# Will this change to a Trainium2 kernel pass its check?

The kernel runs 3 model parts in a row (unet, rnnt, qwen05) on the 8 cores of one Trainium2 chip. It is written with Tile and Bass and kept as a source tree under src/, which a build step joins into one file. The check builds it, runs it in the instruction-level simulator with the race detector on, and compares the outputs with a reference. The source before the change passes.

## The change

~~~diff
--- a/src/common/arena.py
+++ b/src/common/arena.py
@@ -27,6 +27,7 @@
     "zeros": (162, 164),
     "unet more": (164, 165.5),
     "angles": (205, 207.5),
+    "unet out": (205, 206.25),
     "qwen slots": (162, 190),
 }
 class Arena:
--- a/src/rnnt/layer.py
+++ b/src/rnnt/layer.py
@@ -10,8 +10,8 @@
     return first.ahead(k, p, cf.AHEAD)
 def prepare(k, p):
     first.prepare(k, p)
-def steps(k, p, y, yrows, during):
-    lstm.run(k, p, y, yrows)
+def steps(k, p, y, yrows, yout, during):
+    lstm.run(k, p, y, yrows, yout)
     during("steps")
 def mlp(k, p):
     parts = {}
--- a/src/rnnt/lstm.py
+++ b/src/rnnt/lstm.py
@@ -40,7 +40,7 @@
                 rhs = rhs.rearrange("p (n e s) -> p e n s", e=2, s=16)[:, parity]
             mm = add(k, out, p.w_in[:, t, m * 128 : m * 128 + 128], rhs)
     return mm
-def run(k, p, x, xrows):
+def run(k, p, x, xrows, copy):
     nc, v, a, psum = k.nc, k.nc.vector, k.nc.scalar, k.arena.over(*cf.BANKS)
     work = [*p.sig, *p.cand, *p.out, p.cell]
     dve = [*work, *p.fc, *p.ig, p.trail, p.xb, xrows, p.bias]
@@ -63,6 +63,8 @@
                             done.append(s.pe.up(last))
                 ready.append(done)
             states = []
+            if n == cf.STEPS - 1:
+                s.finished(s.dve, s.dve.up(v.tensor_copy(copy[:], xrows[:])), copy)
             for g, tiles in enumerate(cf.GROUPS):
                 count, ps = len(tiles), gates(k, g, n)
                 sig, cand, out, fc, ig = (x[g][:] for x in (p.sig, p.cand, p.out, p.fc, p.ig))
--- a/src/schedule.py
+++ b/src/schedule.py
@@ -19,25 +19,26 @@
     send = k.stream.send
     def in_unet(stage):
         if stage == "conv1":
-            send(unet_load.second(k, u) + rnnt_load.w_in(k, r, 0, 3) + qwen_load.vectors(k, q) + rnnt_load.first(k, r))
+            send(unet_load.second(k, u) + rnnt_load.w_in(k, r, 0, 3))
             qwen_tables.fixed(k, q)
         elif stage == "norm2":
             qwen_tables.vectors(k, q)
             qwen_tables.angles(k, q)
             rnnt_layer.prepare(k, r)
-        elif stage == "ahead":
-            send(rnnt_load.third(k, r))
         elif stage == "conv2":
             send(rnnt_load.w_in(k, r, 3, 5) + qwen_load.mixed(k, w[0], 0, 0))
         elif stage == "heads":
-            send(unet_load.fourth(k, u) + rnnt_load.second(k, r) + qwen_load.up(k, w[0], 0)[:1])
+            send(unet_load.fourth(k, u) + rnnt_load.second(k, r) + rnnt_load.third(k, r))
     def in_rnnt(stage):
         if stage == "steps":
+            unet_layer.send(k, u)
+            send(rnnt_load.fourth(k, r) + qwen_load.projections(k, w[0], 0))
             k.store(0, u.slots, range(6))
-            send(rnnt_load.fourth(k, r) + qwen_load.projections(k, w[0], 0) + qwen_load.mixed(k, w[0], 0, 1))
     def in_qwen(i, stage):
         if stage == "start":
             fill.run(k, k.arena.pairs[2], r.w_in, qwen_config.FILL)
+        elif i == 0 and stage == "project a":
+            send(qwen_load.up(k, w[0], 0)[:1] + qwen_load.mixed(k, w[0], 0, 1))
         elif i == 0 and stage == "project b":
             send(qwen_load.up(k, w[0], 0)[1:] + qwen_load.down(k, w[0], 0))
         elif i == 0 and stage == "up a":
@@ -50,12 +51,12 @@
         elif i == 1 and stage == "project b":
             send(qwen_load.down(k, w[1], 1))
     with tc.manual_schedule(), k.x.open(u.shared + q.shared):
-        send(unet_load.first(k, u))
+        send(unet_load.first(k, u) + qwen_load.vectors(k, q) + rnnt_load.first(k, r))
         k.stream.beside(unet_load.third(k, u))
         k.table("Silu")
         unet_layer.run(k, u, in_unet, lambda: (rnnt_layer.ahead(k, r), [r.w_back, r.state0, *k.arena.over(4)]))
         k.table("Sigmoid")
-        rnnt_layer.steps(k, r, u.y, u.yrows, in_rnnt)
+        rnnt_layer.steps(k, r, u.y, u.yrows, u.yout, in_rnnt)
         k.table("Exp")
         rnnt_layer.mlp(k, r)
         qwen_norm.first(k, q, r.yrows, r)
--- a/src/unet/layer.py
+++ b/src/unet/layer.py
@@ -17,8 +17,7 @@
     heads.run(k, p)
     during("heads")
     leave.residual(k, p)
-    gaps = ahead()
-    during("ahead")
-    leave.run(k, p, *gaps)
+    leave.run(k, p, *ahead())
+def send(k, p):
     leave.send(k, p)
 
--- a/src/unet/leave.py
+++ b/src/unet/leave.py
@@ -28,5 +28,5 @@
         s.dve.wait(s.pe, s.pe.up(turn.blocks(k, banks(1), [p.y[:, m, :] for m in range(5)], 128)))
         s.dve.up(nc.vector.tensor_copy(p.yrows[:], turn.view(banks(1), n, cf.C)))
 def send(k, p):
-    k.x.gather([(cf.ROWS, p.slots[:], p.yrows[:])], "R t c -> S t R c", hold=True)
+    k.x.gather([(cf.ROWS, p.slots[:], p.yout[:])], "R t c -> S t R c", hold=True)
 
--- a/src/unet/plan.py
+++ b/src/unet/plan.py
@@ -7,6 +7,7 @@
         self.wv, self.bv = put("u_wv", [128, 5, 192], BF16), put("u_bv", [128, 192], BF16)
         self.wo = put("u_wo", [128, 5, 640], BF16)
         self.y, self.yrows = put("u_y", [128, 5, 96], BF16), put("u_yrows", [96, 640], BF16)
+        self.yout = k.arena.region("unet out")("u_yout", [96, 640], BF16)
         put = k.arena.region("unet convs")
         self.w1, self.w2 = put("u_w1", [128, 3, 5, 80], BF16), put("u_w2", [128, 3, 5, 80], BF16)
         second = put("u_h1", [80, 768], BF16)
~~~

## Review

Nothing has been printed yet besides the diff, which adds the region "unet out" and moves several sends. Which steps, in which order, does src/schedule.py hold before the change?

~~~text
$ cat -n src/schedule.py | sed -n '1,80p'
1	from src.common import fill
2	from src.common.kernel import Kernel
3	from src.qwen05 import config as qwen_config
4	from src.qwen05 import layer as qwen_layer
5	from src.qwen05 import load as qwen_load
6	from src.qwen05 import norm as qwen_norm
7	from src.qwen05 import plan as qwen_plan
8	from src.qwen05 import tables as qwen_tables
9	from src.rnnt import layer as rnnt_layer
10	from src.rnnt import load as rnnt_load
11	from src.rnnt import plan as rnnt_plan
12	from src.unet import layer as unet_layer
13	from src.unet import load as unet_load
14	from src.unet import plan as unet_plan
15	def run(tc, ins, outs):
16	    k = Kernel(tc, ins, outs)
17	    u, r, q = unet_plan.Plan(k), rnnt_plan.Plan(k), qwen_plan.Plan(k)
18	    w = [qwen_plan.Weights(k, i) for i in range(2)]
19	    send = k.stream.send
20	    def in_unet(stage):
21	        if stage == "conv1":
22	            send(unet_load.second(k, u) + rnnt_load.w_in(k, r, 0, 3) + qwen_load.vectors(k, q) + rnnt_load.first(k, r))
23	            qwen_tables.fixed(k, q)
24	        elif stage == "norm2":
25	            qwen_tables.vectors(k, q)
26	            qwen_tables.angles(k, q)
27	            rnnt_layer.prepare(k, r)
28	        elif stage == "ahead":
29	            send(rnnt_load.third(k, r))
30	        elif stage == "conv2":
31	            send(rnnt_load.w_in(k, r, 3, 5) + qwen_load.mixed(k, w[0], 0, 0))
32	        elif stage == "heads":
33	            send(unet_load.fourth(k, u) + rnnt_load.second(k, r) + qwen_load.up(k, w[0], 0)[:1])
34	    def in_rnnt(stage):
35	        if stage == "steps":
36	            k.store(0, u.slots, range(6))
37	            send(rnnt_load.fourth(k, r) + qwen_load.projections(k, w[0], 0) + qwen_load.mixed(k, w[0], 0, 1))
38	    def in_qwen(i, stage):
39	        if stage == "start":
40	            fill.run(k, k.arena.pairs[2], r.w_in, qwen_config.FILL)
41	        elif i == 0 and stage == "project b":
42	            send(qwen_load.up(k, w[0], 0)[1:] + qwen_load.down(k, w[0], 0))
43	        elif i == 0 and stage == "up a":
44	            k.rows(1, q.out1)
45	            send(qwen_load.projections(k, w[1], 1) + qwen_load.mixed(k, w[1], 1, 0) + qwen_load.mixed(k, w[1], 1, 1))
46	        elif i == 0 and stage == "up b":
47	            send(qwen_load.up(k, w[1], 1)[:1])
48	        elif i == 1 and stage == "project a":
49	            send(qwen_load.up(k, w[1], 1)[1:])
50	        elif i == 1 and stage == "project b":
51	            send(qwen_load.down(k, w[1], 1))
52	    with tc.manual_schedule(), k.x.open(u.shared + q.shared):
53	        send(unet_load.first(k, u))
54	        k.stream.beside(unet_load.third(k, u))
55	        k.table("Silu")
56	        unet_layer.run(k, u, in_unet, lambda: (rnnt_layer.ahead(k, r), [r.w_back, r.state0, *k.arena.over(4)]))
57	        k.table("Sigmoid")
58	        rnnt_layer.steps(k, r, u.y, u.yrows, in_rnnt)
59	        k.table("Exp")
60	        rnnt_layer.mlp(k, r)
61	        qwen_norm.first(k, q, r.yrows, r)
62	        qwen_layer.run(k, q, w, in_qwen)
63	        for h in q.halves:
64	            k.store(2, h.slots, h.tiles)
~~~

src/schedule.py lines 15 to 64 showed its run before the change, with the plans built at lines 17 and 18 and the sends by stage. Which regions does src/common/arena.py define, and how does it place and guard tiles in them?

~~~text
$ cat -n src/common/arena.py | sed -n '1,80p'
1	from concourse import mybir
2	F32, BF16 = mybir.dt.float32, mybir.dt.bfloat16
3	BYTES = {F32: 4, BF16: 2}
4	BANK = 512
5	KB = 1024
6	SIZE = 207 * KB + 512
7	REGIONS = {
8	    "consts": (0, 1.75),
9	    "tables": (1.75, 12.5),
10	    "unet weights": (12.5, 27.5),
11	    "rnnt rows": (12.5, 15.25),
12	    "qwen first": (15.25, 22.5),
13	    "rnnt weights": (27.5, 109),
14	    "unet gathers": (54, 62),
15	    "unet convs": (62, 68.5),
16	    "qwen weights 1": (27.5, 70.5),
17	    "qwen half 0": (70.75, 97.75),
18	    "qwen shared": (97.75, 109),
19	    "qwen half 1": (109, 141.5),
20	    "unet work": (109, 145.5),
21	    "rnnt work": (109, 141.5),
22	    "rnnt vectors": (145.5, 151.5),
23	    "rnnt state": (165.5, 166.25),
24	    "rnnt out": (22.5, 27.5),
25	    "unet slots": (151.75, 161.75),
26	    "qwen weights 0": (162, 205),
27	    "zeros": (162, 164),
28	    "unet more": (164, 165.5),
29	    "angles": (205, 207.5),
30	    "qwen slots": (162, 190),
31	}
32	class Arena:
33	    def __init__(self, tc):
34	        self.nc = tc.nc
35	        self.slab = self.nc.alloc_sbuf_tensor("arena", [128, SIZE], mybir.dt.uint8)
36	        self.base = self.nc.sbuf_base - SIZE
37	        sizes = {0: 2, 2: 1, 3: 1, 4: 2, 6: 2}
38	        self.psum = {n: self.nc.alloc_psum_tensor(f"banks{n}", [128, count, BANK], F32) for n, count in sizes.items()}
39	        self.pairs = {n // 2: self.psum[n] for n in (0, 4, 6)}
40	    def banks(self, n):
41	        return self.psum[n][:, 0, :] if n in self.psum else self.psum[n - 1][:, 1, :]
42	    def over(self, *banks):
43	        return [t for n, t in self.psum.items() if not banks or {n, n + t.shape[1] - 1} & set(banks)]
44	    def region(self, name):
45	        return Region(self, *(int(kb * KB) for kb in REGIONS[name]))
46	class Region:
47	    def __init__(self, arena, at, end):
48	        self.arena, self.at, self.end = arena, at, end
49	    def __call__(self, name, shape, dtype):
50	        size = BYTES[dtype]
51	        for n in shape[1:]:
52	            size *= n
53	        at, self.at = self.at, self.at + -(-size // 32) * 32
54	        assert at % 32 == 0 and self.at <= self.end, (name, self.at / KB, self.end / KB)
55	        return self.arena.nc.alloc_sbuf_tensor_at(name, list(shape), dtype, offset=self.arena.base + at)
~~~

The diff places u_yout in src/unet/plan.py. Which tiles does that plan place, and in which regions?

~~~text
$ cat -n src/unet/plan.py | sed -n '1,60p'
1	from src.common.arena import BF16, F32
2	from src.unet import config as cf
3	class Plan:
4	    def __init__(self, k):
5	        put = k.arena.region("unet weights")
6	        self.wqk, self.wk2, self.wq2 = (put(f"u_w{n}", [128, 5, 128], BF16) for n in ("qk", "k2", "q2"))
7	        self.wv, self.bv = put("u_wv", [128, 5, 192], BF16), put("u_bv", [128, 192], BF16)
8	        self.wo = put("u_wo", [128, 5, 640], BF16)
9	        self.y, self.yrows = put("u_y", [128, 5, 96], BF16), put("u_yrows", [96, 640], BF16)
10	        put = k.arena.region("unet convs")
11	        self.w1, self.w2 = put("u_w1", [128, 3, 5, 80], BF16), put("u_w2", [128, 3, 5, 80], BF16)
12	        second = put("u_h1", [80, 768], BF16)
13	        put = k.arena.region("unet work")
14	        self.xs = put("u_xs", [128, 6, 80], BF16)
15	        self.rows = put("u_rows", [len(cf.GAINS), 80], BF16)
16	        self.qrows = put("u_qrows", [3, 128], BF16)
17	        self.cols, self.qcols = put("u_cols", [80, 10], F32), put("u_qcols", [128, 3], F32)
18	        self.bq8, self.pend = put("u_bq8", [128, 2], F32), put("u_pend", [80, 1], F32)
19	        self.stats, self.w = put("u_stats", [80, 2, 6], F32), put("u_w", [80, 8], F32)
20	        self.x = put("u_x", [80, 768], F32)
21	        self.h = [put("u_h0", [80, 768], BF16), second]
22	        gathers = (put, k.arena.region("unet gathers"))
23	        self.every = [[place(f"u_every{n}{t}", [128, 768], BF16) for t in range(5)] for n, place in enumerate(gathers)]
24	        self.res = put("u_res", [80, 8, 96], F32)
25	        self.mine = put("u_mine", [128, 5, 96], BF16)
26	        self.q, self.k = put("u_q", [64, 768], BF16), put("u_k", [64, 768], BF16)
27	        self.q2, self.k2, self.v = put("u_q2", [128, 96], BF16), put("u_k2", [128, 768], BF16), put("u_v", [128, 6, 192], BF16)
28	        self.p = [place(f"u_p{i}", [128, 768], BF16) for i, place in enumerate((put, put, k.arena.region("unet more")))]
29	        self.pt = [put(f"u_pt{i}", [128, 768], BF16) for i in range(2)]
30	        self.soft = put("u_soft", [128, 8, 4], F32)
31	        self.mix, self.last = [put(f"u_mix{t}", [128, 64], BF16) for t in range(6)], put("u_last", [96, 128], BF16)
32	        self.mixes, self.mixt = put("u_mixes", [96, 8, 64], BF16), put("u_mixt", [128, 5, 96], BF16)
33	        self.resid = put("u_resid", [128, 5, 96], F32)
34	        self.zeros = k.arena.region("zeros")("u_zeros", [128, 512], F32)
35	        k.nc.vector.memset(self.zeros[:], 0.0)
36	        self.slots = k.arena.region("unet slots")("u_slots", [96, 8, 640], BF16)
37	        self.resid_d = k.nc.dram_tensor("u_resid_d", [640, 96], F32)
38	        self.col = {n: self.cols[:, i : i + 1] for i, n in enumerate(cf.GAINS)}
39	        self.norm = [self.stats, self.w, self.cols]
40	        self.shared = [*self.every[0], *self.every[1], self.resid_d, self.mixes, self.slots]
~~~

src/common/arena.py lines 29 and 44 to 55 place tiles by fixed offsets, so u_yout at 205 KB lies in the region "angles"; src/unet/plan.py uses no such region. Which tiles does the qwen plan put in "angles"?

~~~text
$ cat -n src/qwen05/plan.py | sed -n '1,80p'
1	from src.common.arena import BF16, F32
2	from src.qwen05 import config as cf
3	class Weights:
4	    def __init__(self, k, i):
5	        put = k.arena.region(f"qwen weights {i}")
6	        self.layer = i
7	        self.q, self.k, self.v = (put(f"q{i}_w{n}", [128, 7, 128], BF16) for n in "qkv")
8	        self.o = put(f"q{i}_wo", [128, 7, cf.C], BF16)
9	        self.gate, self.up = put(f"q{i}_wg", [128, 7, cf.HID], BF16), put(f"q{i}_wu", [128, 7, cf.HID], BF16)
10	        self.down = put(f"q{i}_wd", [128, 5, cf.C], BF16)
11	class Half:
12	    def __init__(self, k, put, first, shared, slots, g):
13	        self.g, self.tiles, self.lane = g, (2 * g, 2 * g + 1), cf.LANES * g
14	        name = lambda n: f"q{'ab'[g]}_{n}"
15	        [self.bank], at = k.arena.over(cf.X), 2 * cf.ROWS * g
16	        self.span, self.rows = slice(at, at + 2 * cf.ROWS), [slice(at + cf.ROWS * b, at + cf.ROWS * (b + 1)) for b in range(2)]
17	        self.both, self.x = k.arena.banks(cf.X)[self.span, 0 : cf.WIDE], [k.arena.banks(cf.X)[x, 0 : cf.WIDE] for x in self.rows]
18	        self.h, self.cols = put(name("h"), [cf.ROWS, cf.C], BF16), put(name("cols"), [128, cf.KT, cf.ROWS], BF16)
19	        self.sq, self.norm = put(name("sq"), [128, cf.WIDE], BF16), put(name("norm"), [128, 4], F32)
20	        self.ht = first(name("ht"), [128, 8, cf.KT, cf.ROWS], BF16)
21	        self.raw = [put(name(f"raw{i}"), [128, cf.HALF], BF16) for i in range(2)]
22	        self.t1 = [put(name(f"t1{i}"), [128, cf.HALF], BF16) for i in range(2)]
23	        self.t2 = [put(name(f"t2{i}"), [128, cf.HALF], BF16) for i in range(2)]
24	        self.q, self.k = put(name("q"), [128, cf.HALF], BF16), put(name("k"), [128, cf.HALF], BF16)
25	        self.vt, self.v = put(name("vt"), [128, cf.HALF], BF16), put(name("v"), [128, 2, 128], BF16)
26	        self.soft = put(name("soft"), [128, 4, 4], F32)
27	        self.mix = [put(name(f"mix{t}"), [128, 128], BF16) for t in range(2)]
28	        self.mixes, self.mixt = shared(name("mixes"), [cf.ROWS, 8, 128], BF16), put(name("mixt"), [128, 7, cf.ROWS], BF16)
29	        self.hid = put(name("hid"), [128, 5, cf.HALF], BF16)
30	        self.part = [put(name(f"part{t}"), [128, cf.C], BF16) for t in range(2)]
31	        self.parts = [shared(name(f"parts{t}"), [128, cf.C], BF16) for t in range(2)]
32	        self.slots = slots(name("slots"), [cf.ROWS, 8, cf.C], BF16)
33	        self.shared = [self.ht, self.mixes, *self.parts, self.slots]
34	class Plan:
35	    def __init__(self, k):
36	        put = k.arena.region("tables")
37	        self.mask, self.perm = put("q_mask", [128, 128], BF16), put("q_perm", [128, 128], BF16)
38	        self.same, self.fold = put("q_same", [128, 16], F32), put("q_fold", [128, 2, cf.ROWS], BF16)
39	        self.cos, self.sin = put("q_cos", [128, cf.T], BF16), put("q_sin", [128, cf.T], BF16)
40	        self.bv = put("q_bv", [128, 2, 128], BF16)
41	        self.rows, self.cols = put("q_rows", [4 + 4 * cf.KT, 128], BF16), put("q_cols", [128, 4 + 4 * cf.KT], F32)
42	        self.gains = self.cols[:, 4:].rearrange("p (n t) -> p n t", t=cf.KT)
43	        put = k.arena.region("angles")
44	        self.angles = [put(f"q_angle{i}", [128, 4, 32], BF16) for i in range(2)]
45	        self.angles4 = [put(f"q_angle4{i}", [128, 4, 4, 32], BF16) for i in range(2)]
46	        places = [k.arena.region(f"qwen half {g}") for g in range(2)]
47	        put = places[1]
48	        self.p = [put(f"q_p{i}", [128, 512], BF16) for i in range(4)]
49	        self.pt = [put(f"q_pt{i}", [128, 512], BF16) for i in range(2)]
50	        self.sg = [put(f"q_sg{i}", [128, cf.HALF], F32) for i in range(2)]
51	        others = [k.arena.region(f"qwen {name}") for name in ("first", "shared", "slots")]
52	        out = k.arena.region("rnnt out")
53	        self.halves = [Half(k, place, *others, g) for g, place in enumerate(places)]
54	        self.out1 = [out(f"q_out1{t}", [128, cf.FIRST], BF16) for t in range(4)]
55	        self.shared = [*self.out1, *(t for h in self.halves for t in h.shared)]
~~~

The arena lines showed that u_yout and the region "angles" share 205 to 206.25 KB. What does src/qwen05/tables.py write and read, and with which waits?

~~~text
$ cat -n src/qwen05/tables.py | sed -n '1,80p'
1	from concourse import mybir
2	from src.common import columns
3	from src.common import order
4	from src.common.arena import BF16
5	from src.qwen05 import config as cf
6	ALU = mybir.AluOpType
7	def fixed(k, p):
8	    g = k.nc.gpsimd
9	    with order.section(k, pool=[p.mask, p.perm, p.fold, k.c.ident, k.c.ident32, p.same]) as s:
10	        s.pool.up(g.memset(p.mask[:], 0.0))
11	        for b in range(4):
12	            s.pool.up(g.tensor_copy(p.perm[:, b * 32 : b * 32 + 32], k.c.ident[:, (b ^ 1) * 32 : (b ^ 1) * 32 + 32]))
13	        s.pool.up(g.memset(p.fold[:], 0.0))
14	        s.pool.up(g.tensor_copy(p.same[:], k.c.ident32[:, 0:16]))
15	        s.pool.own()
16	        for r in range(1, 8):
17	            s.pool.up(g.tensor_tensor(out=p.same[:], in0=p.same[:], in1=k.c.ident32[:, 16 * r : 16 * r + 16], op=ALU.add))
18	            s.pool.own()
19	        s.pool.up(g.affine_select(out=p.mask[:], in_=p.mask[:], pattern=[[-1, 128]], compare_op=ALU.is_ge, fill=cf.MASKED, base=0, channel_multiplier=1))
20	        for i in range(2):
21	            s.pool.up(g.tensor_copy(p.fold[:, i, 16 * i : 16 * i + 16], p.same[:]))
22	def vectors(k, p):
23	    v, psum = k.nc.vector, k.arena.over(7)
24	    with order.section(k, pe=[p.rows, k.c.ident, *psum], dve=[p.cols, *psum]) as s:
25	        s.dve.wait(s.dve, columns.to_columns(k, s, p.cols[:], p.rows[:], 7))
26	        for i in (0, 2):
27	            s.dve.up(v.tensor_scalar_mul(p.cols[:, i : i + 1], p.cols[:, i : i + 1], 0.125))
28	def angles(k, p):
29	    nc, v, psum = k.nc, k.nc.vector, k.arena.over(5, 6)
30	    dve = [*p.angles, *p.angles4, p.cos, p.sin, *psum]
31	    with order.section(k, pe=[k.c.ident, *p.angles4, *psum], dve=dve) as s:
32	        for n, (src, wide, out, signs) in enumerate(((p.angles[0], p.angles4[0], p.cos, (1, 1)), (p.angles[1], p.angles4[1], p.sin, (-1, 1)))):
33	            for b in range(4):
34	                count = s.dve.up(v.tensor_scalar_mul(wide[:, :, b, :], src[:], float(signs[b % 2])))
35	            s.pe.wait(s.dve, count)
36	            ps = k.arena.banks(5 + n).bitcast(BF16)
37	            for i in range(4):
38	                mm = nc.tensor.transpose(ps[:, i * 128 : i * 128 + 128], wide[:, i, :, :].rearrange("p b c -> p (b c)"), k.c.ident[:])
39	            s.dve.wait(s.pe, s.pe.up(mm))
40	            for g in range(2):
41	                at = slice(256 * g, 256 * g + 256)
42	                s.dve.up(v.tensor_copy(out[:, at].rearrange("p (r i s) -> p i r s", r=8, i=2), ps[:, at].rearrange("p (i r s) -> p i r s", i=2, r=8)))
~~~

The change adds a copy of xrows to yout in src/rnnt/lstm.py. Which waits and engines stand around that copy, and what else in this file touches xrows?

~~~text
$ cat -n src/rnnt/lstm.py | sed -n '1,80p'
1	from concourse import mybir
2	from src.common import order
3	from src.rnnt import config as cf
4	ACTF = mybir.ActivationFunctionType
5	def slots(g):
6	    return [gate * cf.KT + t for gate in (0, 1, 3, 2) for t in cf.GROUPS[g]]
7	def gates(k, g, n):
8	    if g == 0:
9	        return k.arena.banks(cf.BANKS[0]).rearrange("p (m n s) -> p m n s", n=4, s=16)[:, :, n, :]
10	    count = 4 * len(cf.GROUPS[g])
11	    return k.arena.banks(cf.BANKS[1 + n % 2])[:, 0 : 32 * count].rearrange("p (m n s) -> p m n s", n=2, s=16)[:, :, n // 2, :]
12	def add(k, out, lhs, rhs):
13	    return k.nc.tensor.matmul(out, lhsT=lhs, rhs=rhs, start=False, stop=True, skip_group_check=True)
14	def recur(k, p, g, n, tiles, state):
15	    out = gates(k, g, n)
16	    for x, m in enumerate(slots(g)):
17	        for t in tiles:
18	            yield lambda x=x, m=m, t=t: add(k, out[:, x, :], p.w_back[:, t, m * 128 : m * 128 + 128], state(t))
19	def seed(k, p):
20	    at = 0
21	    for g, banks in ((0, cf.BANKS[:1]), (1, cf.BANKS[1:])):
22	        count, width = 4 * len(cf.GROUPS[g]), 64 // len(banks)
23	        for bank in banks:
24	            out = k.arena.banks(bank)[:, 0 : count * width].rearrange("p (m s) -> p m s", s=width)
25	            rhs = p.seed[:, at : at + count].unsqueeze(2).broadcast_to([128, count, width])
26	            mm = k.nc.tensor.matmul(out, lhsT=k.c.ident[:], rhs=rhs, start=True, stop=True, skip_group_check=True)
27	        at += count
28	    return mm
29	def first_step(k, p):
30	    state = lambda t: p.state0[:, t * 16 : t * 16 + 16]
31	    return [mm for g in range(2) for mm in recur(k, p, g, 0, range(cf.KT), state)]
32	def drive(k, p, g, x, parity=None):
33	    for i, m in enumerate(slots(g)):
34	        for t in range(cf.KT):
35	            rhs = x[:, t, 0 : cf.ROWS]
36	            if parity is None:
37	                out = k.arena.banks(cf.BANKS[0])[:, i * 64 : i * 64 + 64]
38	            else:
39	                out = k.arena.banks(cf.BANKS[1 + parity])[:, i * 32 : i * 32 + 32].rearrange("p (n s) -> p n s", s=16)
40	                rhs = rhs.rearrange("p (n e s) -> p e n s", e=2, s=16)[:, parity]
41	            mm = add(k, out, p.w_in[:, t, m * 128 : m * 128 + 128], rhs)
42	    return mm
43	def run(k, p, x, xrows):
44	    nc, v, a, psum = k.nc, k.nc.vector, k.nc.scalar, k.arena.over(*cf.BANKS)
45	    work = [*p.sig, *p.cand, *p.out, p.cell]
46	    dve = [*work, *p.fc, *p.ig, p.trail, p.xb, xrows, p.bias]
47	    with order.section(k, pe=[p.w_in, x, p.w_back, p.trail, *psum], act=[*work, *psum], dve=dve) as s:
48	        s.dve.up(v.tensor_add(p.xb[:].rearrange("t b c -> t (b c)"), xrows[0 : cf.ROWS, :], p.bias[:, 0, :]))
49	        ready = [[s.pe.up(drive(k, p, 0, x)), s.pe.up(drive(k, p, 1, x, 0))]]
50	        s.pe.up(drive(k, p, 1, x, 1))
51	        states = []
52	        for n in range(cf.STEPS):
53	            if n:
54	                state, done = (lambda t: p.trail[:, t, n * 16 - 16 : n * 16]), []
55	                for known, tiles in enumerate(cf.GROUPS):
56	                    s.pe.wait(s.dve, states[known])
57	                    for g in range(2):
58	                        for x, mm in enumerate(recur(k, p, g, n, tiles, state)):
59	                            last = mm()
60	                            if n == cf.STEPS - 1 and known == g == x == 0:
61	                                k.stream.open(last)
62	                        if known:
63	                            done.append(s.pe.up(last))
64	                ready.append(done)
65	            states = []
66	            for g, tiles in enumerate(cf.GROUPS):
67	                count, ps = len(tiles), gates(k, g, n)
68	                sig, cand, out, fc, ig = (x[g][:] for x in (p.sig, p.cand, p.out, p.fc, p.ig))
69	                cell, trail = (x[:, tiles[0] : tiles[-1] + 1, :] for x in (p.cell, p.trail))
70	                s.act.wait(s.pe, ready[n][g])
71	                sigmoids = s.act.up(a.activation(out=sig, in_=ps[:, 0 : 3 * count, :], func=ACTF.Sigmoid))
72	                tanh = s.act.up(a.activation(out=cand, in_=ps[:, 3 * count :, :], func=ACTF.Tanh))
73	                s.dve.wait(s.act, sigmoids)
74	                s.dve.up(v.tensor_mul(fc, sig[:, count : 2 * count, :], cell))
75	                s.dve.wait(s.act, tanh)
76	                s.dve.up(v.tensor_mul(ig, sig[:, 0:count, :], cand))
77	                s.dve.own()
78	                s.act.wait(s.dve, s.dve.up(v.tensor_add(cell, fc, ig)))
79	                s.dve.wait(s.act, s.act.up(a.activation(out=out, in_=cell, func=ACTF.Tanh)))
80	                states.append(s.dve.up(v.tensor_mul(trail[:, :, n * 16 : n * 16 + 16], sig[:, 2 * count :, :], out)))
~~~

The diff moves sends between stages, and no printed line yet shows how src/ counts them. Which files does src/ hold?

~~~text
$ wc -l src/*
    1 src/NAME
  206 src/build.py
   55 src/common/arena.py
   63 src/common/attend.py
    6 src/common/columns.py
   21 src/common/consts.py
   31 src/common/exchange.py
   12 src/common/fill.py
   38 src/common/groupnorm.py
   25 src/common/kernel.py
   10 src/common/matmul.py
   53 src/common/order.py
    3 src/common/roots.py
   36 src/common/stream.py
    9 src/common/turn.py
    6 src/main.py
   17 src/qwen05/config.py
   31 src/qwen05/down.py
   22 src/qwen05/fold.py
   43 src/qwen05/heads.py
   32 src/qwen05/layer.py
   33 src/qwen05/load.py
   19 src/qwen05/mixed.py
   69 src/qwen05/norm.py
   55 src/qwen05/plan.py
   53 src/qwen05/project.py
   42 src/qwen05/tables.py
   42 src/qwen05/up.py
   13 src/rnnt/config.py
   15 src/rnnt/down.py
   28 src/rnnt/first.py
   24 src/rnnt/layer.py
   23 src/rnnt/load.py
   80 src/rnnt/lstm.py
   30 src/rnnt/plan.py
   22 src/rnnt/project.py
   33 src/rnnt/up.py
   64 src/schedule.py
   18 src/shards.py
   11 src/unet/config.py
   14 src/unet/conv.py
    6 src/unet/enter.py
   29 src/unet/heads.py
   23 src/unet/layer.py
   31 src/unet/leave.py
   25 src/unet/load.py
   50 src/unet/norms.py
   40 src/unet/plan.py
   51 src/unet/project.py
 1663 total
~~~

src/qwen05/plan.py lines 43 to 45 put q_angle and q_angle4 tiles in "angles", so u_yout lies on q_angle tiles, which src/qwen05/tables.py lines 33 to 34 read on the vector engine. How do s.finished, up, wait and section in src/common/order.py work?

~~~text
$ cat -n src/common/order.py | sed -n '1,53p'
1	from contextlib import contextmanager
2	class Line:
3	    def __init__(self, tc, engine, name):
4	        self.engine, self.sem, self.n = engine, tc.alloc_semaphore(name), 0
5	    def up(self, inst):
6	        inst.then_inc(self.sem, 1)
7	        self.n += 1
8	        return self.n
9	    def wait(self, other, n):
10	        if n > 0:
11	            self.engine.wait_ge(other.sem, n)
12	    def own(self):
13	        self.wait(self, self.n)
14	class Lines:
15	    def __init__(self, tc):
16	        nc = tc.nc
17	        self.pe, self.act, self.dve = Line(tc, nc.tensor, "pe"), Line(tc, nc.scalar, "act"), Line(tc, nc.vector, "dve")
18	        self.pool = Line(tc, nc.gpsimd, "pool")
19	        self.early = []
20	    def finished(self, line, n, *tensors):
21	        self.early.append((line, n, tensors))
22	@contextmanager
23	def section(k, **uses):
24	    done, lines = {}, k.lines
25	    lines.early = []
26	    for name in uses:
27	        getattr(lines, name).n = 0
28	    with k.tc.tile_critical(done=done):
29	        yield lines
30	        for line, n, tensors in [(getattr(lines, e), getattr(lines, e).n, t) for e, t in uses.items()] + lines.early:
31	            done.setdefault((line.sem, n), []).extend(t[:] for t in tensors)
32	def joined(k, *stages):
33	    uses = {}
34	    for stage in stages:
35	        for line, tensors in stage.uses().items():
36	            uses[line] = uses.get(line, []) + tensors
37	    with section(k, **uses) as s:
38	        for stage in stages:
39	            stage.emit(s)
40	    for stage in stages:
41	        stage.send()
42	class Stage:
43	    def __init__(self, k):
44	        self.k = k
45	    def uses(self):
46	        return {}
47	    def send(self):
48	        pass
49	class Table(Stage):
50	    def __init__(self, k, func):
51	        self.k, self.func = k, func
52	    def emit(self, s):
53	        self.k.table(self.func)
~~~

The gather is now issued after the steps section. How does src/common/exchange.py do a held gather, and on which semaphores?

~~~text
$ cat -n src/common/exchange.py | sed -n '1,31p'
1	from contextlib import contextmanager
2	GROUPS = [list(range(8))]
3	RING, LANES = 3, 11
4	class Exchange:
5	    def __init__(self, k):
6	        self.k, self.rounds = k, []
7	    @contextmanager
8	    def open(self, outs):
9	        with self.k.tc.collective(replica_groups=GROUPS, shared_outs=[t[:] for t in outs], sems=RING + LANES) as self.cc:
10	            yield
11	            for i in range(max(0, len(self.rounds) - RING), len(self.rounds)):
12	                self.read(i)
13	    def read(self, i):
14	        sources = self.rounds[i]
15	        count = self.k.nc.gpsimd.remote_dma_broadcast_local_sem_inc * len(sources)
16	        self.cc.wait_inc(self.cc.sems[i % RING], count, acquire_for_writing=sources, block_collective=True)
17	    def gather(self, moves, pattern, hold=False):
18	        self.round(moves, hold, repeat=pattern)
19	    def scatter(self, moves, pattern):
20	        self.round(moves, rearrange=pattern)
21	    def round(self, moves, hold=False, **pattern):
22	        n, lanes = len(self.rounds), {}
23	        if n >= RING:
24	            self.read(n - RING)
25	        self.rounds.append([src for _, _, src in moves])
26	        for lane, dst, src in moves:
27	            sem, into = self.cc.sems[RING + lane], lanes.setdefault(lane, [0, []])
28	            into[0] += self.cc.remote_dma_broadcast_einops(dst, src, remote_sem=sem, local_sem=self.cc.sems[n % RING], **pattern)
29	            into[1].append(dst)
30	        for lane, (count, dsts) in lanes.items():
31	            self.cc.wait_inc(self.cc.sems[RING + lane], count, acquire=dsts, block_collective=hold)
~~~

src/common/order.py lines 21, 30 and 31 give an early tensor a done entry at its own count. Open hazards: u_yout on the angles tiles, and out1 in "rnnt out" (22.5 to 27.5 KB) against u_yrows. src/schedule.py line 61 calls qwen_norm.first. What precedes the gather into out1 in src/qwen05/norm.py?

~~~text
$ cat -n src/qwen05/norm.py | sed -n '10,69p'
10	    def uses(self):
11	        k, h, psum = self.k, self.h, self.k.arena.over(self.bank)
12	        return dict(pe=[h.h, k.c.ident, *psum], act=[h.bank, h.sq, h.norm, h.h], dve=[h.bank, h.norm, h.h, self.p.cols, *psum], pool=[h.norm, k.c.neg_half])
13	    def step(self, s, step):
14	        v, h, n = self.k.nc.vector, self.h, self.h.norm
15	        if step == 0:
16	            s.act.wait(s.pe, s.pe.n)
17	            s.dve.wait(s.act, s.act.up(self.k.nc.scalar.activation(
18	                out=h.sq[h.span, :], in_=h.both, func=ACTF.Square, scale=cf.C**-0.5, accum_out=n[h.span, 0:1])))
19	            for b in range(2):
20	                s.dve.up(v.tensor_copy(n[h.rows[b], 1:2], n[h.rows[1 - b], 0:1]))
21	            s.dve.own()
22	            s.pool.wait(s.dve, s.dve.up(v.tensor_scalar(
23	                out=n[h.span, 2:3], in0=n[h.span, 0:1], scalar1=n[h.span, 1:2], scalar2=cf.EPS, op0=ALU.add, op1=ALU.add)))
24	            self.rooted = roots.inverse(self.k, s, n[h.span, 3:4], n[h.span, 2:3], h.span.start)
25	        elif step == 1:
26	            s.dve.wait(s.pool, self.rooted)
27	            s.act.wait(s.pool, self.rooted)
28	            scale = [n[rows, 3:4] for rows in h.rows]
29	            self.scaled = [(s.dve, s.dve.up(v.tensor_scalar_mul(h.h[:, 0 : cf.WIDE], h.x[0], scale[0])))]
30	            self.scaled.append((s.act, s.act.up(self.k.nc.scalar.activation(out=h.h[:, cf.WIDE :], in_=h.x[1], func=ACTF.Copy, scale=scale[1]))))
31	        elif step == 2:
32	            for line, count in self.scaled:
33	                s.pe.wait(line, count)
34	            ps = self.k.arena.banks(self.bank)
35	            s.dve.wait(s.pe, s.pe.up(turn.blocks(self.k, ps, [h.h[:, t * 128 : t * 128 + 128] for t in range(cf.KT)], cf.ROWS)))
36	            ps = turn.view(ps, 128, cf.KT * cf.ROWS).rearrange("p (k s) -> p k s", s=cf.ROWS)
37	            gain = self.p.gains[:, self.gain, :].unsqueeze(2).broadcast_to([128, cf.KT, cf.ROWS])
38	            s.finished(s.dve, s.dve.up(v.tensor_tensor(out=h.cols[:], in0=ps, in1=gain, op=ALU.mult)), h.cols)
39	    def send(self):
40	        send(self.k, self.h)
41	def send(k, h, hold=False):
42	    k.x.gather([(h.lane + cf.ROW, h.ht[:].rearrange("p r k s -> p r (k s)"), h.cols[:].rearrange("p k s -> p (k s)"))], "R p f -> S p R f", hold)
43	def first(k, p, rows, work):
44	    nc, v, n, twice = k.nc, k.nc.vector, work.w, slice(0, cf.C - cf.FIRST)
45	    psum = k.arena.over(2)
46	    pe = [rows, work.scaled, k.c.ident, *psum, *k.arena.over(cf.X)]
47	    with order.section(k, act=[rows, work.sq, n], pe=pe, dve=[rows, work.sq, work.scaled, n, p.cols, *psum], pool=[n, k.c.neg_half]) as s:
48	        s.act.up(nc.scalar.activation(out=work.sq[:, twice.stop :], in_=rows[:, twice.stop :], func=ACTF.Square, scale=cf.C**-0.5, accum_out=n[:, 0:1]))
49	        s.dve.up(v.scalar_tensor_tensor(out=work.sq[:, twice], in0=rows[:, twice], scalar=2.0 / cf.C, in1=rows[:, twice], op0=ALU.mult, op1=ALU.mult, accum_out=n[:, 1:2]))
50	        s.dve.wait(s.act, s.act.n)
51	        s.dve.own()
52	        s.pool.wait(s.dve, s.dve.up(v.tensor_scalar(out=n[:, 2:3], in0=n[:, 0:1], scalar1=n[:, 1:2], scalar2=cf.EPS, op0=ALU.add, op1=ALU.add)))
53	        for h in p.halves:
54	            mine = k.c.ident[0:64, 32 * h.g : 32 * h.g + 32]
55	            for b, at, part in ((0, 0, slice(0, cf.WIDE)), (1, 0, slice(cf.WIDE, cf.FIRST)), (1, cf.FIRST - cf.WIDE, twice)):
56	                out = h.x[b][:, at : at + part.stop - part.start]
57	                s.pe.up(nc.tensor.matmul(out, lhsT=mine, rhs=rows[:, part], start=at == 0, stop=True, skip_group_check=True))
58	        s.dve.wait(s.pool, roots.inverse(k, s, n[:, 3:4], n[:, 2:3]))
59	        s.pe.wait(s.dve, s.dve.up(v.tensor_scalar_mul(work.scaled[:], rows[:], n[:, 3:4])))
60	        s.dve.wait(s.pe, s.pe.up(turn.blocks(k, k.arena.banks(2), [work.scaled[:, t * 128 : t * 128 + 128] for t in range(cf.FIRST // 128)], 64)))
61	        ps = turn.view(k.arena.banks(2), 128, cf.FIRST // 2).rearrange("p (k s) -> p k s", s=64)
62	        for h in p.halves:
63	            for lo, hi in ((0, 5), (5, 7)):
64	                gain = p.gains[:, 0, lo:hi].unsqueeze(2).broadcast_to([128, hi - lo, cf.ROWS])
65	                done = s.dve.up(v.tensor_tensor(out=h.cols[:, lo:hi, :], in0=ps[:, 0 : hi - lo, 32 * h.g : 32 * h.g + 32], in1=gain, op=ALU.mult))
66	            s.finished(s.dve, done, h.cols)
67	    for h in p.halves:
68	        send(k, h, hold=h.g == 1)
69	    k.x.gather([(cf.OUT, p.out1[t][:], rows[16 * t : 16 * t + 16, :]) for t in range(4)], "R s c -> S (R s) c")
~~~

src/qwen05/norm.py lines 38 and 10 to 12 show h.cols reported early without being in uses, as u_yout is; lines 67 to 69 send out1 after a held gather. src/common/order.py line 28 hands done to Tile. Which lines of docs/ describe done= and the entry of a critical section?

~~~text
$ grep -rnE 'done=|[Cc]ritical section.*(wait|clear|reset)|tile_critical.*(wait|clear|reset|sem)' docs
(library or docs, not printed)
~~~

The docs grep pointed to docs/trainium-docs/programming-models/02-tile.md lines 135 to 160. Which waits enter a section with done?

~~~text
$ cat -n docs/trainium-docs/programming-models/02-tile.md | sed -n '132,192p'
(library or docs, not printed)
~~~

The 02-tile page, lines 147 to 160, showed that with done= Tile holds each body instruction behind prior accesses to its operands, and holds later code that depends on what the body did with a listed tile until that tile's value is reached. It also showed that two tensors which alloc_sbuf_tensor_at placed on shared bytes under different names count as aliases, unless the kernel builds its own SBTensorHandle for one, and that at the edges of a body and in code outside it Tile orders accesses to them like overlapping accesses to one tensor. Does the check on the changed kernel agree?

## Verdict

1. The change copies u_yrows to u_yout on the vector engine in the last LSTM step, gathers from u_yout after the LSTM section and moves loads.
2. Memory: u_yout (205 to 206.25 KB) lies on q_angle tiles, read in src/qwen05/tables.py lines 33 to 38 during norm2. Tile orders such aliases outside a section's body and at its edges, and the vector engine waits there for both groups of transposes. "qwen weights 0" ends at 205 KB and "qwen slots" at 190 KB.
3. The gather waits for the copy: order.py lines 20 to 31 list u_yout at the count of the copy, as norm.py line 38 does for h.cols.
4. Remote writes to out1 (22.5 to 27.5 KB) cover u_y and u_yrows. Peers send them in norm.py line 69, after the held unet gather, which now follows the copy and so the reads of u_yrows.
5. Weighs most: step 2 with step 4; both are ordered. Left open: the other users of u_zeros were not read; likely unaffected.

Forecast: passes.

## The check

~~~text
tile_stack_unet_rnnt_qwen05.py: 47 modules, 1509 lines
Relative error of output 0 in the simulator: 2.671e-03
Relative error of output 1 in the simulator: 3.643e-03
Relative error of output 2 in the simulator: 4.241e-03
1 passed
~~~

## What the pass rests on

The check passed. Safety rests most on the value under which src/rnnt/lstm.py reports u_yout, since Tile makes the gather in src/unet/leave.py wait for that value. If the listed value is one lower, does anything else keep the gather behind the copy?

The finished value of u_yout is the count of the copy itself, and it makes the unet gather wait for the vector engine to write u_yout. One less is the count of the last trail product before the copy, which is reached while the copy has yet to write. Nothing else that was read orders the gather's read of u_yout behind the copy on the same core, so the race detector should name the vector engine's write and the remote DMA's read of u_yout.

~~~diff
--- a/src/rnnt/lstm.py
+++ b/src/rnnt/lstm.py
@@ -64,7 +64,7 @@
                 ready.append(done)
             states = []
             if n == cf.STEPS - 1:
-                s.finished(s.dve, s.dve.up(v.tensor_copy(copy[:], xrows[:])), copy)
+                s.finished(s.dve, s.dve.up(v.tensor_copy(copy[:], xrows[:])) - 1, copy)
             for g, tiles in enumerate(cf.GROUPS):
                 count, ps = len(tiles), gates(k, g, n)
                 sig, cand, out, fc, ig = (x[g][:] for x in (p.sig, p.cand, p.out, p.fc, p.ig))
~~~

Data race: the build should succeed, and the race detector should raise RaceCondition on u_yout between the vector engine's copy and the gather's read of it. A bad read of the old angle bytes is less likely.

~~~text
tile_stack_unet_rnnt_qwen05.py: 47 modules, 1509 lines
E   concourse.bass_interp.WorkerFailure: Worker process crashed during simulation: 1 (exit code 1), 2 (exit code 1), 3 (exit code 1), 4 (exit code 1), 5 (exit code 1), 6 (exit code 1), 7 (exit code 1), 8 (exit code 1)
E   Worker 1 raised RuntimeError: Attempt to read data for sbuf tensor timed_kernel/u_yout_117 (id: 20) accessed memory that's potentially conflicting with
E     - timed_kernel/q_angle0_212 (debug: Some(OpDebugInfo(OpDebugInfoData { op_name: None, tensorizer_id: None, filename: Some("tile_stack_unet_rnnt_qwen05.py"), lineno: Some(59), bass_funcname: Some("common_arena__Region.__call__"), kernel_name: Some("test_tile_stack_unet_rnnt_qwen05:timed_kernel"), 
E     - timed_kernel/q_angle1_213 (debug: Some(OpDebugInfo(OpDebugInfoData { op_name: None, tensorizer_id: None, filename: Some("tile_stack_unet_rnnt_qwen05.py"), lineno: Some(59), bass_funcname: Some("common_arena__Region.__call__"), kernel_name: Some("test_tile_stack_unet_rnnt_qwen05:timed_kernel"), 
E     - timed_kernel/q_angle40_214 (debug: Some(OpDebugInfo(OpDebugInfoData { op_name: None, tensorizer_id: None, filename: Some("tile_stack_unet_rnnt_qwen05.py"), lineno: Some(59), bass_funcname: Some("common_arena__Region.__call__"), kernel_name: Some("test_tile_stack_unet_rnnt_qwen05:timed_kernel"), 
E    [len(self.mem_ids) = 195]
E   caused by RuntimeError: in instruction I-1806: OpDebugInfo(OpDebugInfoData { op_name: None, tensorizer_id: None, filename: Some("tile_stack_unet_rnnt_qwen05.py"), lineno: Some(110), bass_funcname: Some("common_exchange__Exchange.round"), kernel_name: Some("test_tile_stack_unet_rnnt_qwen05:timed_kernel"), 
E   (The other workers' errors are in this exception's `raised`, and on stderr.)
1 failed
~~~

## Why

In src/rnnt/lstm.py the vector engine copies xrows to u_yout, and s.finished lists u_yout at the count of that copy on semaphore dve. The gather in src/unet/leave.py, traced after the section, waits for this value, and the check passed. With the value one lower, the count of the trail product before the copy, all eight workers crashed: worker 1's read of u_yout in Exchange.round met memory potentially conflicting with q_angle0, q_angle1 and q_angle40. The runs do not isolate the order of the copy after the angle reads, or the moved loads.

The try slipped in ranking a RaceCondition above a bad read; the bad read was printed.

In these runs the unet gather held where the tile it reads was listed at a value reached only once its last write was done, and failed where u_yout was listed one lower.

Read before the verdict: src/schedule.py:1-80, src/common/arena.py:1-80, src/unet/plan.py:1-60, src/qwen05/plan.py:1-80, src/qwen05/tables.py:1-80, src/rnnt/lstm.py:1-80, src/common/order.py:1-53, src/common/exchange.py:1-31, src/qwen05/norm.py:10-69, docs/trainium-docs/programming-models/02-tile.md:132-192.
